# Will this change to a Trainium2 kernel pass its check?

The kernel runs 3 model parts in a row (falcon3, mt5d, qwen306) on the 8 cores of one Trainium2 chip. It is written with Tile and Bass and kept as a source tree under src/, which a build step joins into one file. The check builds it, runs it in the instruction-level simulator with the race detector on, and compares the outputs with a reference. The source before the change passes.

## The change

~~~diff
--- a/src/common/exchange.py
+++ b/src/common/exchange.py
@@ -33,6 +33,16 @@
             self.cc.remote_dma(slot(rank), src, remote_sem=sem, pid=target.pnc, routing_id=target.rid,
                                dma_engine_mask=route(arm, rank, 0))
         return sem, dst
+    def to_pair(self, dst, slot, src):
+        sem = self.free.pop(0)
+        for arm in self.tc.SwitchCoreId([mybir.EngineType.Pool], n=ARMS):
+            rank, count = arm.logical % 8, 0
+            for to in (rank ^ 1, rank):
+                target = core_of(arm, to)
+                self.cc.remote_dma(slot(rank % 2), src, remote_sem=sem, pid=target.pnc, routing_id=target.rid,
+                                   dma_engine_mask=route(arm, rank, to))
+                count += route(arm, to, rank).bit_count()
+            self.cc.wait_inc(sem, count, acquire=[dst])
     def first_has(self, *arrivals):
         for arm in self.tc.SwitchCoreId([mybir.EngineType.Pool], n=ARMS):
             if arm.logical % 8 == 0:
--- a/src/common/shards.py
+++ b/src/common/shards.py
@@ -1,8 +1,7 @@
 ALL = ("core_a", "core_b", "hbm")
-KV = ("core_a", "core_b")
 def spec():
     falcon3 = {
-        "falcon3_w_q": (None, ALL), "falcon3_w_k": (None, KV), "falcon3_w_v": (None, KV),
+        "falcon3_w_q": (None, ALL), "falcon3_w_k": (None, ALL), "falcon3_w_v": (None, ALL),
         "falcon3_w_o": (None, ALL), "falcon3_g_m": (ALL,),
         "falcon3_w_gate": (None, ALL), "falcon3_w_up": (None, ALL), "falcon3_w_down": (ALL, None),
     }
--- a/src/falcon3/attention.py
+++ b/src/falcon3/attention.py
@@ -35,11 +35,13 @@
         full = k.pe.transpose(b[:, 128 * j:128 * j + 128], p.p[t][:, 128 * j:128 * j + 128], c.ident[:])
     k.V.wait(k.P.up(full))
     turned = k.V.up(k.dve.tensor_copy(p.pT[t][:, 0:t + 1, :], b[:, 0:128 * (t + 1)].rearrange("p (j n) -> p j n", n=128)))
-    k.P.wait(turned, *p.v_in[:t + 1])
-    o = k.bank[4 + t]
+    k.P.wait(turned)
+    o, v = k.bank[4 + t], p.v2[:].rearrange("p i (t d) -> p i t d", t=2)
     for d in range(2):
-        for j in range(t + 1):
-            mm = k.pe.matmul(o[:, 128 * d:128 * d + 128], p.v[:, j, d::2], p.pT[t][:, j, :], start=j == 0, stop=j == t)
+        for i in range(2):
+            for j in range(t + 1):
+                mm = k.pe.matmul(o[64 * i:64 * i + 64, 128 * d:128 * d + 128], v[:, i, j, d::2], p.pT[t][:, j, :], start=j == 0, stop=j == t,
+                                 skip_group_check=True)
     line.wait(k.P.up(mm))
     return line.up(copy(p.mix[t][:], o[:, 0:256]))
 def second(k):
--- a/src/falcon3/front.py
+++ b/src/falcon3/front.py
@@ -46,7 +46,7 @@
     p.factors_in = norms.rsqrt(k, p.small[:, 0:2], p.small[:, 0:2], DIM, ssq)
 def plain_tables(k):
     p, c = k.f, k.c
-    b = k.bank[6].bitcast(BF16)
+    b = k.bank[3].bitcast(BF16)
     k.P.wait(c.rows_in)
     for i, src in enumerate((p.cos_rows, p.sin_rows)):
         for t in range(2):
@@ -64,58 +64,66 @@
     p = k.f
     k.V.wait(p.plain_in, *p.rbc_in)
     return k.V.up(k.dve.tensor_tensor(p.tables[:], p.plain[:], p.rbc[:].unsqueeze(1).to_broadcast([128, 2, 256]), ALU.mult))
-def project(k, name, bank, h):
+def project_q(k, h):
     p = k.f
-    w = getattr(p, "w" + name)
-    k.P.wait(p.w_in[name][h])
-    for j in range(8 * h, 8 * h + 8):
-        k.P.wait(p.xT_in[j // 4])
+    for j in range(8):
         for m in range(2):
-            mm = k.pe.matmul(k.bank[bank][:, 256 * m:256 * m + 256], w[:, j, 128 * m:128 * m + 128], p.xT[:, j, :],
-                             start=j == 0 and m == 0, stop=j == 15, skip_group_check=True)
+            mm = k.pe.matmul(k.bank[4][:, 256 * m:256 * m + 256], p.wq[h][:, j, 128 * m:128 * m + 128], p.xT[:, 8 * h + j, :],
+                             start=h == 0 and j == 0 and m == 0, stop=h == 1 and j == 7, skip_group_check=True)
     return k.P.up(mm)
-def project_v(k, h, t):
+def own_k(k):
     p = k.f
-    k.P.wait(p.w_in["v"][h], p.plain_in, p.rbc_in[0])
-    for j in range(8 * h, 8 * h + 8):
-        mm = k.pe.matmul(k.bank[6 + t][:, 0:256], p.xT[:, j, 128 * t:128 * t + 128], p.wv[:, j, :], start=j == 0, stop=j == 15)
+    for j in range(16):
+        k.P.wait(p.w_in["k"][j // 8], p.xT_in[j // 4])
+        mm = k.pe.matmul(k.bank[5][:, 0:256], p.wk[:, j, :], p.xT[:, j, :], start=j == 0, stop=j == 15)
+    k.V.wait(k.P.up(mm))
+    k.V.up(k.dve.tensor_copy(p.k_own[:], k.bank[5][:, 0:256]))
+def project_v(k):
+    p = k.f
+    for j in range(16):
+        for t in range(2):
+            mm = k.pe.matmul(k.bank[6][:, 128 * t:128 * t + 128], p.xT[:, j, 128 * t:128 * t + 128], p.wv[:, j, :], start=j == 0 and t == 0,
+                             stop=j == 15, skip_group_check=True)
     return k.P.up(mm)
-def take_v(k, t, full):
-    p = k.f
-    k.A.wait(full)
-    p.v_in.append(k.A.up(k.act.activation(p.v[:, t, :], k.bank[6 + t][:, 0:256], ACT.Copy, scale=p.small[:, t:t + 1])))
-def turn(k, bank, out, full, tables, ready, t, line, eng):
-    p, half = k.f, slice(128 * t, 128 * t + 128)
-    b = k.bank[bank][:].rearrange("p (h n) -> p h n", h=2)[:, :, half]
-    k.V.wait(full, ready)
-    k.dve.tensor_tensor(p.t1[:, :, half], b, tables[:, 0, half].unsqueeze(1).to_broadcast([128, 2, 128]), ALU.mult)
-    both = k.V.up(k.dve.tensor_tensor(p.t2[:, :, half], b, tables[:, 1, half].unsqueeze(1).to_broadcast([128, 2, 128]), ALU.mult))
+def send_k(k):
+    k.x.to_pair(k.f.k2[:], lambda i: k.f.k2[:, i, :], k.f.k_own[:])
+def send_v(k):
+    k.x.to_pair(k.f.v2[:], lambda i: k.f.v2[:, i, :], k.f.v_own[:].rearrange("p t d -> p (t d)"))
+def turn(k, src, out, ready, tables, temps, t, line, eng):
+    (t1, t2), half = temps, slice(128 * t, 128 * t + 128)
+    k.V.wait(*ready)
+    k.dve.tensor_tensor(t1[:, :, half], src[:, :, half], tables[:, 0, half].unsqueeze(1).to_broadcast([128, 2, 128]), ALU.mult)
+    both = k.V.up(k.dve.tensor_tensor(t2[:, :, half], src[:, :, half], tables[:, 1, half].unsqueeze(1).to_broadcast([128, 2, 128]), ALU.mult))
     line.wait(both)
-    eng.tensor_tensor(out[:, 0, half], p.t1[:, 0, half], p.t2[:, 1, half], ALU.subtract)
-    return line.up(eng.tensor_tensor(out[:, 1, half], p.t1[:, 1, half], p.t2[:, 0, half], ALU.add))
-def run(k):
-    p = k.f
+    eng.tensor_tensor(out[:, 0, half], t1[:, 0, half], t2[:, 1, half], ALU.subtract)
+    return line.up(eng.tensor_tensor(out[:, 1, half], t1[:, 1, half], t2[:, 0, half], ALU.add))
+def first(k):
     warm(k, 7, 5)
     transpose_x(k)
     token_factors(k)
-    project(k, "q", 4, 0)
-    project(k, "k", 5, 0)
+    own_k(k)
+def second(k):
+    p = k.f
+    v = project_v(k)
     plain_tables(k)
-    q = project(k, "q", 4, 1)
+    project_q(k, 0)
     factor_rows(k)
-    kk = project(k, "k", 5, 1)
-    p.q_in = [turn(k, 4, p.q, q, p.plain, p.plain_in, t, k.V, k.dve) for t in range(2)]
-    tables = factor_tables(k)
-    p.k_in = [turn(k, 5, p.k, kk, p.tables, tables, t, line, eng) for t, (line, eng) in enumerate(((k.V, k.dve), (k.G, k.pool)))]
-    project_v(k, 0, 0)
+    p.q_full = project_q(k, 1)
+    k.A.wait(v)
+    for t in range(2):
+        last = k.act.activation(p.v_own[:, t, :], k.bank[6][:, 128 * t:128 * t + 128], ACT.Copy, scale=p.small[:, t:t + 1])
+    k.A.up(last)
+def third(k):
+    p = k.f
+    tables, k2, q = [factor_tables(k)], p.k2, k.bank[4][:].rearrange("p (h n) -> p h n", h=2)
+    p.k_in = [turn(k, k2, p.k, tables, p.tables, p.temps[0], 0, k.V, k.dve)]
+    p.q_in = [turn(k, q, p.q, [p.q_full, p.plain_in], p.plain, p.temps[1], 0, k.V, k.dve)]
+    p.k_in.append(turn(k, k2, p.k, tables, p.tables, p.temps[0], 1, k.G, k.pool))
     exps = attention.scores(k, 0)
+    p.q_in.append(turn(k, q, p.q, [], p.plain, p.temps[1], 1, k.G, k.pool))
     rows = attention.weigh(k, 0, exps)
-    project_v(k, 0, 1)
-    ready = attention.maxima(k, 1)
-    p.v_in = []
-    take_v(k, 0, project_v(k, 1, 0))
-    exps = attention.exps(k, 1, ready)
-    attention.mixed(k, 0, rows, k.V, k.dve.tensor_copy)
+    warm(k, 7, 6)
+    attention.mixed(k, 0, rows, k.A, k.act.copy)
+    exps = attention.exps(k, 1, attention.maxima(k, 1))
     p.rows = attention.weigh(k, 1, exps)
-    take_v(k, 1, project_v(k, 1, 1))
 
--- a/src/falcon3/load.py
+++ b/src/falcon3/load.py
@@ -13,13 +13,11 @@
     return dst, src[:, lo:hi]
 def qkv(k):
     p = k.f
-    p.w_in = {"q": [], "k": [], "v": []}
-    for names in ("qk", "v"):
-        for h in range(2):
-            for n in names:
-                w = getattr(p, "w" + n)
-                src = k.ins["falcon3_w_" + n].rearrange("(p kt) n -> p kt n", kt=16)
-                p.w_in[n].append(k.w.load(w, w[:, 8 * h:8 * h + 8, :], src[:, 8 * h:8 * h + 8, :]))
+    wk, wv, wq = (k.ins["falcon3_w_" + n].rearrange("(p kt) n -> p kt n", kt=16) for n in "kvq")
+    p.w_in = {"k": [k.w.load(p.wk, p.wk[:, 8 * h:8 * h + 8, :], wk[:, 8 * h:8 * h + 8, :]) for h in range(2)]}
+    k.w.load(p.wv, p.wv[:], wv)
+    for h in range(2):
+        k.w.load(p.wq[h], p.wq[h][:], wq[:, 8 * h:8 * h + 8, :])
 def gain(k):
     p, b = k.f, k.batch[0]
     b.load(p.gain_raw, p.gain_raw[:], k.ins["falcon3_g_a"].rearrange("(p kt) -> p kt", p=128))
--- a/src/falcon3/plan.py
+++ b/src/falcon3/plan.py
@@ -8,7 +8,8 @@
         A = a.region("A")
         self.x_rows = A.take("f_x_rows", [128, 2, 2048], BF16, EARLY)
         self.xT = A.take("f_xT", [128, 16, 256], BF16, EARLY)
-        self.wq, self.wk, self.wv = (A.take(f"f_w{n}", [128, 16, 256], BF16, EARLY) for n in "qkv")
+        self.wq = [A.take(f"f_wq{h}", [128, 8, 256], BF16, EARLY) for h in range(2)]
+        self.wk, self.wv = (A.take(f"f_w{n}", [128, 16, 128], BF16, EARLY) for n in "kv")
         self.wo = A.take("f_wo", [128, 16, 256], BF16, (F_FRONT, F_WO2))
         B = a.region("B0"), a.region("B1")
         self.gate, self.up = ([r.take(f"f_{n}{g}", [128, 4, 1024], BF16, (F_FRONT, F_FFN)) for g in range(4)] for r, n in zip(B, ("gate", "up")))
@@ -27,13 +28,16 @@
             (144, M_SELF), (368, Q_FFN)))]
         self.junk = a.region("E", 8).take("f_junk", [128, 2048], BF16, EARLY)
         S = a.region("S", 0, 8)
-        self.q, self.k, self.v = (S.take(f"f_{n}", [128, 2, 256], BF16, (F_FRONT, F_ATT)) for n in "qkv")
+        self.q, self.k = (S.take(f"f_{n}", [128, 2, 256], BF16, (F_FRONT, F_ATT)) for n in "qk")
+        self.k2, self.v2 = (S.take(f"f_{n}2", [128, 2, 256], BF16, (F_FRONT, F_ATT)) for n in "kv")
         self.mix = [S.take(f"f_mix{t}", [128, 256], BF16, (F_ATT, F_WO2)) for t in range(2)]
         self.x_ownT = S.take("f_x_ownT", [128, 2, 256], BF16, (F_FRONT, F_WO2))
         self.rbc = S.take("f_rbc", [128, 256], F32, (F_FRONT, F_FFN2))
-        self.small = S.take("f_small", [128, 16], F32, (F_FRONT, F_FFN))
+        H = a.region("A", 46)
+        self.small = H.take("f_small", [128, 16], F32, (F_FRONT, F_FFN))
+        self.k_own, self.v_own = H.take("f_k_own", [128, 256], BF16, EARLY), H.take("f_v_own", [128, 2, 128], BF16, EARLY)
         F = a.region("S", 8, 9)
-        self.t1, self.t2 = (F.take(f"f_t{i}", [128, 2, 256], F32, EARLY) for i in (1, 2))
+        self.temps = [[r.take(f"f_{n}t{i}", [128, 2, 256], F32, EARLY) for i in range(2)] for n, r in (("k", F), ("q", a.region("E", 12)))]
         self.tables = F.take("f_tables", [128, 2, 256], F32, EARLY)
         self.cos_rows, self.sin_rows = (F.take(f"f_{n}_rows", [128, 2, 128], BF16, EARLY) for n in ("cos", "sin"))
         self.diag = F.take("f_diag", [128, 2, 128], F32, EARLY)
--- a/src/schedule.py
+++ b/src/schedule.py
@@ -29,7 +29,13 @@
         load.wo(k)
         load.gate_up(k, 0, "gate")
         k.c.make_rest(k)
-        front.run(k)
+        front.first(k)
+    front.send_k(k)
+    with Section(k):
+        front.second(k)
+    front.send_v(k)
+    with Section(k):
+        front.third(k)
     attention.send(k, 0)
     with Section(k):
         attention.second(k)
@@ -202,8 +208,8 @@
     m.l_norm = Columns(k, m_config.TILES, m_config.LEAD, m_config.DIM, m.l_sq, m.l_r)
     q.norm = Columns(k, q_config.TILES, q_config.SEQ, q_config.DIM, q.sq, q.r)
     k.turner = cache.Turner(k)
-    into = (*f.mix_all, *f.x1_all, f.ssq_all, f.x1_own, *f.part_in, m.h_all, m.r_all, m.part_in, m.l_in, m.next_in, q.sum1, q.sum2)
-    k.x = Exchange(k, 24, [t[:] for t in into] + [t[:, :] for t in (k.y0_all, k.y1_all)])
+    into = (f.k2, f.v2, *f.mix_all, *f.x1_all, f.ssq_all, f.x1_own, *f.part_in, m.h_all, m.r_all, m.part_in, m.l_in, m.next_in, q.sum1, q.sum2)
+    k.x = Exchange(k, 26, [t[:] for t in into] + [t[:, :] for t in (k.y0_all, k.y1_all)])
     with tc.manual_schedule():
         falcon3(k)
         mt5d(k)
~~~

## Review

The first hunk of the diff adds Exchange.to_pair. This read opens src/common/exchange.py, the file of that hunk. Which semaphores, slots and waits do the existing sends use, what does first_has do, and how are free semaphores counted?

~~~text
$ cat -n src/common/exchange.py | sed -n '1,75p'
1	from concourse import mybir
2	from concourse.libnrt import ArmIdentity, get_dma_mask_from_physical
3	ARMS = 128
4	def core_of(arm, rank):
5	    first = int(arm) - int(arm) % 8
6	    chip = [ArmIdentity(first + q, n=ARMS) for q in range(8)]
7	    return next(a.pa for a in chip if a.logical % 8 == rank)
8	def route(arm, source, target):
9	    return get_dma_mask_from_physical(core_of(arm, source).phys, core_of(arm, target).phys)
10	class Exchange:
11	    def __init__(self, k, sems, shared):
12	        self.tc = k.tc
13	        self.block = k.tc.collective(replica_groups=[list(range(8))], sems=sems, shared_outs=shared)
14	        self.cc = self.block.__enter__()
15	        self.free = list(self.cc.sems)
16	    def send(self, dst, src, late, **pattern):
17	        sem = self.free.pop(0)
18	        arrival = sem, self.cc.remote_dma_broadcast_einops(dst, src, remote_sem=sem, **pattern), dst
19	        if late:
20	            return arrival
21	        self.arrive(arrival)
22	    def arrive(self, arrival, block=False):
23	        sem, inc, dst = arrival
24	        self.cc.wait_inc(sem, inc, acquire=[dst], block_collective=block)
25	    def gather(self, dst, src, pattern, late=False):
26	        return self.send(dst, src, late, repeat=pattern)
27	    def scatter(self, dst, src, pattern):
28	        self.send(dst, src, False, rearrange=pattern)
29	    def to_first(self, dst, slot, src):
30	        sem = self.free.pop(0)
31	        for arm in self.tc.SwitchCoreId([mybir.EngineType.Pool], n=ARMS):
32	            rank, target = arm.logical % 8, core_of(arm, 0)
33	            self.cc.remote_dma(slot(rank), src, remote_sem=sem, pid=target.pnc, routing_id=target.rid,
34	                               dma_engine_mask=route(arm, rank, 0))
35	        return sem, dst
36	    def first_has(self, *arrivals):
37	        for arm in self.tc.SwitchCoreId([mybir.EngineType.Pool], n=ARMS):
38	            if arm.logical % 8 == 0:
39	                for sem, dst in arrivals:
40	                    self.cc.wait_inc(sem, sum(route(arm, r, 0).bit_count() for r in range(8)), acquire=[dst])
41	    def close(self):
42	        self.block.__exit__(None, None, None)
~~~

The existing sends each pop one semaphore; first_has announces the sum of route bit counts into rank 0, inside a SwitchCoreId that names Pool, while to_pair places its sends and its wait_inc in one switch. This read opens src/falcon3/front.py from the hunks. Who reads and writes banks 3, 6 and 7, x_rows, small and the junk tile before the change?

~~~text
$ cat -n src/falcon3/front.py | sed -n '1,80p'
1	from src.common import norms
2	from src.common.arena import BF16
3	from src.common.kernel import ACT, ALU
4	from src.common.warm import warm
5	from src.falcon3 import attention
6	from src.falcon3.config import DIM, SCALE
7	def transpose_x(k):
8	    p, c = k.f, k.c
9	    p.xT_in, free = [], {}
10	    for i in range(8):
11	        t, q = i // 4, i % 4
12	        b = k.bank[q].bitcast(BF16)
13	        k.P.wait(p.x_in[t], c.ident_in, free.get(q))
14	        for m in range(4):
15	            full = k.pe.transpose(b[:, 128 * m:128 * m + 128], p.x_rows[:, t, 4 * q + m::16], c.ident[:])
16	        full = k.P.up(full)
17	        out = p.xT[:, 4 * q:4 * q + 4, 128 * t:128 * t + 128]
18	        if i % 2 == 0:
19	            k.V.wait(full, p.gain_in)
20	            gain = p.gain[:, 4 * q:4 * q + 4].unsqueeze(2).to_broadcast([128, 4, 128])
21	            free[q] = k.V.up(k.dve.tensor_tensor(out, b[:, 0:512].rearrange("p (m n) -> p m n", m=4), gain, ALU.mult))
22	        else:
23	            k.A.wait(full, p.gain_in)
24	            for m in range(4):
25	                last = k.act.activation(out[:, m, :], b[:, 128 * m:128 * m + 128], ACT.Copy, scale=p.gain[:, 4 * q + m:4 * q + m + 1])
26	            free[q] = k.A.up(last)
27	        if t:
28	            p.xT_in.append(free[q])
29	def own_x(k):
30	    p = k.f
31	    b = k.bank[3].bitcast(BF16)
32	    k.P.wait(k.c.core_in)
33	    for m in range(2):
34	        for t in range(2):
35	            full = k.pe.transpose(b[:, 256 * m + 128 * t:256 * m + 128 * t + 128], p.x_own[:, t, m::2], k.c.ident[:])
36	    k.A.wait(k.P.up(full))
37	    k.V.wait(k.c.cols_in, k.A.up(k.act.copy(p.x_ownT[:], b[:, 0:512].rearrange("p (m n) -> p m n", m=2))))
38	    gain = k.c.col("falcon3_g_m").rearrange("p r m -> p (r m)").unsqueeze(2).to_broadcast([128, 2, 256])
39	    k.V.up(k.dve.tensor_tensor(p.x_gained[:], p.x_ownT[:], gain, ALU.mult))
40	def token_factors(k):
41	    p, ssq = k.f, None
42	    k.A.wait(k.c.ones_in)
43	    for t in range(2):
44	        k.A.wait(p.x_in[t], ssq)
45	        ssq = k.A.up(k.act.activation(p.junk[:], p.x_rows[:, t, :], ACT.Square, accum_out=p.small[:, t:t + 1]))
46	    p.factors_in = norms.rsqrt(k, p.small[:, 0:2], p.small[:, 0:2], DIM, ssq)
47	def plain_tables(k):
48	    p, c = k.f, k.c
49	    b = k.bank[6].bitcast(BF16)
50	    k.P.wait(c.rows_in)
51	    for i, src in enumerate((p.cos_rows, p.sin_rows)):
52	        for t in range(2):
53	            full = k.pe.transpose(b[:, 256 * i + 128 * t:256 * i + 128 * t + 128], src[:, t, :], c.ident[:])
54	    k.V.wait(k.P.up(full))
55	    out = p.plain[:].rearrange("p i (n t) -> p i t n", t=2)
56	    p.plain_in = k.V.up(k.dve.tensor_copy(out, b[:, 0:512].rearrange("p (i t n) -> p i t n", i=2, t=2)))
57	def factor_rows(k):
58	    p = k.f
59	    k.P.wait(k.c.ones_in, p.xT_in[2])
60	    p.rbc_in = [norms.across(k, p.rbc[:, 128 * t:128 * t + 128], p.small[:, t:t + 1], p.diag, k.bank[bank], t, p.factors_in)
61	                for t, bank in enumerate((7, 2))]
62	    p.scale_in = k.V.up(k.dve.tensor_scalar(p.small[:, 2:4], p.small[:, 0:2], SCALE, None, ALU.mult))
63	def factor_tables(k):
64	    p = k.f
65	    k.V.wait(p.plain_in, *p.rbc_in)
66	    return k.V.up(k.dve.tensor_tensor(p.tables[:], p.plain[:], p.rbc[:].unsqueeze(1).to_broadcast([128, 2, 256]), ALU.mult))
67	def project(k, name, bank, h):
68	    p = k.f
69	    w = getattr(p, "w" + name)
70	    k.P.wait(p.w_in[name][h])
71	    for j in range(8 * h, 8 * h + 8):
72	        k.P.wait(p.xT_in[j // 4])
73	        for m in range(2):
74	            mm = k.pe.matmul(k.bank[bank][:, 256 * m:256 * m + 256], w[:, j, 128 * m:128 * m + 128], p.xT[:, j, :],
75	                             start=j == 0 and m == 0, stop=j == 15, skip_group_check=True)
76	    return k.P.up(mm)
77	def project_v(k, h, t):
78	    p = k.f
79	    k.P.wait(p.w_in["v"][h], p.plain_in, p.rbc_in[0])
80	    for j in range(8 * h, 8 * h + 8):
~~~

The diff also moves tiles in src/falcon3/plan.py, into region A at 46 and region E at 12. This read opens that file from the hunks. Which tiles, lifetimes and offsets lie beside f_small, f_k_own, f_v_own, the q temporaries and f_junk?

~~~text
$ cat -n src/falcon3/plan.py | sed -n '1,75p'
1	from src.common.arena import BF16, F32
2	from src.falcon3.config import DOWN
3	from src.common.stages import F_ATT, F_DOWN, F_FFN, F_FFN2, F_FRONT, F_WO, F_WO2, M_CO, M_FFN, M_MID, M_OUT, M_QKV, M_SELF, Q_FFN, Q_OUT
4	EARLY = (F_FRONT, F_FRONT)
5	class Plan:
6	    def __init__(self, a):
7	        self.ffn_in = {}
8	        A = a.region("A")
9	        self.x_rows = A.take("f_x_rows", [128, 2, 2048], BF16, EARLY)
10	        self.xT = A.take("f_xT", [128, 16, 256], BF16, EARLY)
11	        self.wq, self.wk, self.wv = (A.take(f"f_w{n}", [128, 16, 256], BF16, EARLY) for n in "qkv")
12	        self.wo = A.take("f_wo", [128, 16, 256], BF16, (F_FRONT, F_WO2))
13	        B = a.region("B0"), a.region("B1")
14	        self.gate, self.up = ([r.take(f"f_{n}{g}", [128, 4, 1024], BF16, (F_FRONT, F_FFN)) for g in range(4)] for r, n in zip(B, ("gate", "up")))
15	        C = a.region("C")
16	        self.down_in = [[], [], []]
17	        self.down = [C.take(f"f_down{i}", [128, 8, 128 * (DOWN[i + 1] - DOWN[i])], BF16, (F_FFN, M_CO)) for i in range(3)]
18	        self.x_gained = a.region("C").take("f_x_gained", [128, 2, 256], F32, (F_FRONT, F_WO2))
19	        E = a.region("E")
20	        self.mix_all = [E.take(f"f_mix_all{t}", [128, 8, 256], BF16, (F_ATT, F_WO2)) for t in range(2)]
21	        self.x1_all = [E.take(f"f_x1_all{t}", [128, 8, 256], BF16, (F_WO, F_FFN2)) for t in range(2)]
22	        self.x1_own = E.take("f_x1_own", [128, 8, 64], BF16, (F_WO2, Q_FFN))
23	        self.ssq_all = E.take("f_ssq_all", [8, 256], F32, (F_WO, F_FFN))
24	        self.part_in = [a.region(r, at).take(f"f_part_in{i}", [128, 8, n], BF16, live) for i, (r, at, n, live) in enumerate((
25	            ("E", 0, 144, (F_DOWN, M_QKV)), ("A", 40, 368, (M_CO, Q_FFN))))]
26	        self.part = [a.region("E", 8 + 2.25 * i).take(f"f_part{i}", [128, 8, n], BF16, (F_DOWN, last)) for i, (n, last) in enumerate((
27	            (144, M_SELF), (368, Q_FFN)))]
28	        self.junk = a.region("E", 8).take("f_junk", [128, 2048], BF16, EARLY)
29	        S = a.region("S", 0, 8)
30	        self.q, self.k, self.v = (S.take(f"f_{n}", [128, 2, 256], BF16, (F_FRONT, F_ATT)) for n in "qkv")
31	        self.mix = [S.take(f"f_mix{t}", [128, 256], BF16, (F_ATT, F_WO2)) for t in range(2)]
32	        self.x_ownT = S.take("f_x_ownT", [128, 2, 256], BF16, (F_FRONT, F_WO2))
33	        self.rbc = S.take("f_rbc", [128, 256], F32, (F_FRONT, F_FFN2))
34	        self.small = S.take("f_small", [128, 16], F32, (F_FRONT, F_FFN))
35	        F = a.region("S", 8, 9)
36	        self.t1, self.t2 = (F.take(f"f_t{i}", [128, 2, 256], F32, EARLY) for i in (1, 2))
37	        self.tables = F.take("f_tables", [128, 2, 256], F32, EARLY)
38	        self.cos_rows, self.sin_rows = (F.take(f"f_{n}_rows", [128, 2, 128], BF16, EARLY) for n in ("cos", "sin"))
39	        self.diag = F.take("f_diag", [128, 2, 128], F32, EARLY)
40	        self.gain, self.gain_raw = F.take("f_gain", [128, 16], F32, EARLY), F.take("f_gain_raw", [128, 16], BF16, EARLY)
41	        W = a.region("S", 8, 8)
42	        self.x1f = [W.take(f"f_x1f{t}", [128, 2, 128], F32, (F_WO, F_FFN)) for t in range(2)]
43	        self.x1g = [W.take(f"f_x1g{t}", [128, 256], BF16, (F_WO, F_FFN)) for t in range(2)]
44	        self.sq = [W.take(f"f_sq{t}", [128, 256], BF16, (F_WO, F_WO2)) for t in range(2)]
45	        self.x1b = W.take("f_x1b", [128, 8, 64], BF16, (F_WO, F_FFN))
46	        self.ssq = W.take("f_ssq", [1, 256], F32, (F_WO, F_FFN))
47	        self.diag2 = W.take("f_diag2", [128, 2, 128], F32, (F_WO, F_FFN))
48	        T = a.region("S", 17, 4)
49	        self.p = [T.take(f"f_p{t}", [128, 256], BF16, (F_ATT, F_ATT)) for t in range(2)]
50	        self.pT = [T.take(f"f_pT{t}", [128, 2, 128], BF16, (F_ATT, F_ATT)) for t in range(2)]
51	        self.plain = a.region("S", 20).take("f_plain", [128, 2, 256], BF16, EARLY)
52	        self.x_own = a.region("S", 19).take("f_x_own", [128, 2, 256], BF16, (F_FRONT, F_ATT))
53	        self.hid = a.region("S", 0).take("f_hid", [128, 8, 256], BF16, (F_FFN, M_CO))
54	        self.act = [a.region("S", 4 + 3 * t).take(f"f_act{t}", [128, 256], F32, (F_FFN, F_FFN2)) for t in range(2)]
55	        self.glu = [a.region("S", 16 + 2 * t).take(f"f_glu{t}", [128, 2, 256], F32, (F_FFN, F_FFN2)) for t in range(2)]
56	        Y = a.region("S", 8, 5)
57	        self.y0T = Y.take("f_y0T", [128, 16, 32], BF16, (F_DOWN, Q_OUT))
58	        self.y0r = Y.take("f_y0r", [32, 2048], BF16, (M_OUT, Q_OUT))
~~~

The diff splits one Section of src/schedule.py into three with send_k and send_v between them. This read opens that file from the hunk. What stands inside the first Section, what follows it, and where do Section and the engine lines come from?

~~~text
$ cat -n src/schedule.py | sed -n '1,75p'
1	from src.common.consts import Consts
2	from src.common.exchange import Exchange
3	from src.common.kernel import Kernel
4	from src.common.lines import Section
5	from src.common.norms import Columns
6	from src.common.warm import warm
7	from src.falcon3 import attention, down, ffn, front, load, plan, reduce, wo
8	from src.mt5d import attention as m_attention, config as m_config, cross, ffn as m_ffn, lead, load as m_load, memory, out, plan as m_plan, qkv, reduce as m_reduce
9	from src.qwen306 import attention as q_attention, cache, config as q_config, ffn as q_ffn, load as q_load, plan as q_plan, qkv as q_qkv
10	LN_EXP, SILU, GELU = "natural_log_exp_and_others", "silu_and_others", "gelu_apprx_tanh_and_others"
11	def tables(k, name):
12	    k.act.preload_act_table_set(name)
13	def falcon3(k):
14	    p = k.f
15	    with Section(k):
16	        tables(k, LN_EXP)
17	        k.w.depth = 6
18	        load.x(k)
19	        k.c.make(k)
20	        load.gain(k)
21	        load.turn_rows(k)
22	        k.c.load(k)
23	        k.rank = k.pool.partition_id()
24	        load.own_x(k)
25	        k.c.load_core(k)
26	        load.qkv(k)
27	        k.sp_rank = k.sp.partition_id()
28	        k.head = k.sp_rank % m_config.ACTIVE
29	        load.wo(k)
30	        load.gate_up(k, 0, "gate")
31	        k.c.make_rest(k)
32	        front.run(k)
33	    attention.send(k, 0)
34	    with Section(k):
35	        attention.second(k)
36	    attention.send(k, 1)
37	    with Section(k):
38	        k.c.turn_cols(k, k.bank[6])
39	        front.own_x(k)
40	        warm(k, 4, 11)
41	    for t in range(2):
42	        with Section(k):
43	            if t == 0:
44	                k.w.hold_sent(p.mix[1])
45	                load.gate_up(k, 0, "up", 0, 1)
46	            wo.run(k, t)
47	        wo.send(k, t)
48	    with Section(k):
49	        wo.squares(k)
50	        wo.residual(k)
51	        warm(k, 4, 14)
52	    wo.send_squares(k)
53	    wo.send_residual(k)
54	    with Section(k):
55	        k.w.hold_sent(p.x1g[1])
56	        k.w.depth = 4
57	        load.gate_up(k, 0, "up", 1, 2)
58	        load.gate_up(k, 1)
59	        ffn.start(k)
60	        for group in (2, 3):
61	            load.gate_up(k, group)
62	        load.down(k, 0, 4)
63	        k.w.depth = 6
64	        ffn.finish(k, lambda: tables(k, SILU))
65	        down.first(k)
66	        down.product(k, (4, 5))
67	        m_load.self_attention(k)
68	        k.w.depth = 4
69	        load.down(k, 1, 4)
70	        load.down(k, 2, 4)
71	    down.send(k)
72	def mt5d(k):
73	    p = k.m
74	    with Section(k):
75	        qkv.masks(k)
~~~

The sends now stand between Sections, and small, k_own and v_own lie in region A from 46, where f_part_in1 starts at 40. Lines 38 to 40 of schedule.py run warm beside own_x. Section and the waits of the lines come from the imported src/common/lines.py, so this read opens it. How does a wait work across Sections, and what does Section reset?

~~~text
$ cat -n src/common/lines.py | sed -n '1,80p'
1	class Counter:
2	    def __init__(self, k, name):
3	        self.k, self.sem, self.n, self.base, self.clocks = k, k.tc.alloc_semaphore(name), 0, 0, {}
4	        k.counters.append(self)
5	    def up(self, ins, by=1, line=None):
6	        ins.then_inc(self.sem, by)
7	        self.n += by
8	        self.clocks[self.n] = dict(line.seen)
9	        return self, self.n
10	def implies(mark, other):
11	    (who, n), (c, m) = mark, other
12	    return n >= m if who is c else who.clocks[n].get(c, 0) >= m
13	class Line(Counter):
14	    def __init__(self, k, eng, name):
15	        super().__init__(k, name)
16	        self.eng, self.seen, self.name, self.open = eng, {}, name, set()
17	    def up(self, ins):
18	        mark = super().up(ins, 1, self)
19	        for touched in self.open:
20	            self.k.section.touch(mark, *touched)
21	        self.open = set()
22	        return mark
23	    def wait(self, *marks):
24	        for m in marks:
25	            if m is None:
26	                continue
27	            who, n = m
28	            if n > who.base and n > self.seen.get(who, 0):
29	                self.eng.wait_ge(who.sem, n - who.base)
30	                for c, v in (*who.clocks[n].items(), (who, n)):
31	                    self.seen[c] = max(v, self.seen.get(c, 0))
32	class Engine:
33	    def __init__(self, line):
34	        self.line = line
35	    def __getattr__(self, name):
36	        method, line = getattr(self.line.eng, name), self.line
37	        def call(*args, **kw):
38	            named = (("out" if i == 0 else "", a) for i, a in enumerate(args))
39	            for key, a in (*named, *kw.items()):
40	                if hasattr(a, "tensor"):
41	                    line.open.add((a.tensor.name, key in ("out", "accum_out")))
42	            return method(*args, **kw)
43	        return call
44	class Section:
45	    def __init__(self, k):
46	        self.k, self.done, self.last = k, {}, {}
47	    def __enter__(self):
48	        for c in self.k.counters:
49	            c.base = c.n
50	        self.body = self.k.tc.tile_critical(done=self.done)
51	        self.body.__enter__()
52	        self.k.section = self
53	        return self
54	    def touch(self, mark, name, writes):
55	        who, n = mark
56	        self.last.setdefault((name, writes), {})[who] = n
57	    def marks(self, name):
58	        found = dict(self.last.get((name, True), {}))
59	        if not (found and name in self.k.arena.constants):
60	            for who, n in self.last.get((name, False), {}).items():
61	                found[who] = max(n, found.get(who, 0))
62	        found = list(found.items())
63	        return [m for m in found if not any(implies(o, m) for o in found if o is not m)]
64	    def __exit__(self, *exc):
65	        if exc[0] is None:
66	            for c in self.k.counters:
67	                if c.n > c.base:
68	                    self.done[c.sem, c.n - c.base] = []
69	                assert not getattr(c, "open", None), f"{c.name}: no mark behind the uses of {c.open}"
70	            for name in dict.fromkeys(name for name, _ in self.last):
71	                for who, n in self.marks(name):
72	                    self.done.setdefault((who.sem, n - who.base), []).append(self.k.arena.tensors[name][:])
73	        self.k.section = None
74	        return self.body.__exit__(*exc)
~~~

The plan places tiles by region and offset, but region starts and sizes are not in the lines read. This grep follows the calls to region from plan.py. Which other tiles start in regions A, E and S, at what offset, and where are the regions sized?

~~~text
$ grep -rnE 'region\(|class (Arena|Region)|REGIONS|stages|regions|F_FRONT, |EARLY' src
src/qwen306/plan.py:2:from src.common.stages import F_FFN2, M_CO, M_FFN, M_SELF, Q_ATT, Q_FFN, Q_OUT, Q_QKV
src/qwen306/plan.py:6:        B = a.region("B1")
src/qwen306/plan.py:9:        self.kT = a.region("A", 24).take("q_kT", [128, 16, 512], BF16, (M_CO, Q_ATT))
src/qwen306/plan.py:10:        C = a.region("C")
src/qwen306/plan.py:12:        self.sum1 = a.region("X").take("q_sum1", [128, 8, 128], BF16, (M_CO, Q_OUT))
src/qwen306/plan.py:13:        self.sum2 = a.region("B0", 29.5).take("q_sum2", [128, 8, 128], BF16, (M_CO, Q_OUT))
src/qwen306/plan.py:14:        A = a.region("A")
src/qwen306/plan.py:21:        E = a.region("E", 0, 8)
src/qwen306/plan.py:44:        S = a.region("S", 13, 5)
src/common/stages.py:1:F_FRONT, F_ATT, F_WO, F_WO2, F_FFN, F_FFN2, F_DOWN, F_DOWN2 = range(8)
src/common/arena.py:3:REGIONS = {"K": 7, "A": 48, "B0": 32, "B1": 32, "C": 32, "D": 15, "E": 18, "S": 21, "X": 2.5}
src/common/arena.py:11:class Arena:
src/common/arena.py:13:        self.nc, self.total = nc, int(sum(REGIONS.values()) * KIB)
src/common/arena.py:29:    def region(self, name, at=0.0, size=None):
src/common/arena.py:30:        names = list(REGIONS)
src/common/arena.py:31:        start = int(sum(REGIONS[n] for n in names[:names.index(name)]) * KIB)
src/common/arena.py:32:        end = start + int(REGIONS[name] * KIB)
src/common/arena.py:35:class Region:
src/common/consts.py:4:from src.common.stages import END, F_FRONT
src/common/consts.py:7:LIFE = (F_FRONT, END)
src/common/consts.py:18:        region = k.arena.region("K")
src/mt5d/plan.py:2:from src.common.stages import F_DOWN, F_DOWN2, F_FFN2, F_FRONT, M_CO, M_CROSS, M_FFN, M_OUT, M_QKV, M_SELF, Q_ATT, Q_QKV
src/mt5d/plan.py:6:        A = a.region("A", 24, 15)
src/mt5d/plan.py:9:        D = a.region("D")
src/mt5d/plan.py:11:            setattr(self, n, D.take("m_" + n, [128, 6, 128], BF16, (F_FRONT, M_CROSS)))
src/mt5d/plan.py:13:            setattr(self, n, D.take("m_" + n, [128, 768], BF16, (F_FRONT, M_CO)))
src/mt5d/plan.py:14:        self.ck = D.take("m_ck", [128, 640], BF16, (F_FRONT, M_CROSS))
src/mt5d/plan.py:15:        self.cv = D.take("m_cv", [128, 5, 128], BF16, (F_FRONT, M_CROSS))
src/mt5d/plan.py:16:        B = a.region("B0")
src/mt5d/plan.py:39:        S = a.region("S", 4, 4)
src/mt5d/plan.py:50:        S = a.region("S", 13, 8)
src/mt5d/plan.py:56:        S = a.region("S", 13, 8)
src/falcon3/plan.py:3:from src.common.stages import F_ATT, F_DOWN, F_FFN, F_FFN2, F_FRONT, F_WO, F_WO2, M_CO, M_FFN, M_MID, M_OUT, M_QKV, M_SELF, Q_FFN, Q_OUT
src/falcon3/plan.py:4:EARLY = (F_FRONT, F_FRONT)
src/falcon3/plan.py:8:        A = a.region("A")
src/falcon3/plan.py:9:        self.x_rows = A.take("f_x_rows", [128, 2, 2048], BF16, EARLY)
src/falcon3/plan.py:10:        self.xT = A.take("f_xT", [128, 16, 256], BF16, EARLY)
src/falcon3/plan.py:11:        self.wq, self.wk, self.wv = (A.take(f"f_w{n}", [128, 16, 256], BF16, EARLY) for n in "qkv")
src/falcon3/plan.py:12:        self.wo = A.take("f_wo", [128, 16, 256], BF16, (F_FRONT, F_WO2))
src/falcon3/plan.py:13:        B = a.region("B0"), a.region("B1")
(66 lines in all)
~~~

The rest of src/falcon3/front.py is replaced by the diff, and the mixed step is called from it. This read opens src/falcon3/attention.py from the hunk. Which banks do scores, maxima, exps, weigh and mixed use, which waits guard q, k and v, and where does send stand?

~~~text
$ cat -n src/falcon3/attention.py | sed -n '1,60p'
1	from src.common.arena import BF16
2	from src.common.kernel import ACT, ALU, X
3	def maxima(k, t):
4	    p, c = k.f, k.c
5	    n = 128 * (t + 1)
6	    b = k.bank[t]
7	    k.P.wait(p.q_in[t], *p.k_in[:t + 1])
8	    for d in range(2):
9	        k.pe.matmul(b[:, 0:n], p.q[:, d, 128 * t:128 * t + 128], p.k[:, d, 0:n], start=d == 0, stop=d == 1)
10	    mm = k.pe.matmul(b[:, n - 128:n], c.ident[:], c.causal[:], start=False, stop=True, skip_group_check=True)
11	    m = p.small[:, 4 + 4 * t:5 + 4 * t]
12	    k.V.wait(k.P.up(mm))
13	    k.V.wait(k.V.up(k.dve.reduce_max(m, b[:, 0:n], X)))
14	    return k.V.up(k.dve.tensor_scalar(m, m, p.small[:, 2 + t:3 + t], -1.0, ALU.mult, ALU.mult))
15	def exps(k, t, ready):
16	    p = k.f
17	    n = 128 * (t + 1)
18	    m, r = (p.small[:, i + 4 * t:i + 1 + 4 * t] for i in (4, 5))
19	    k.A.wait(ready)
20	    return k.A.up(k.act.activation(p.p[t][:, 0:n], k.bank[t][:, 0:n], ACT.Exp, bias=m, scale=p.small[:, 2 + t:3 + t], accum_out=r))
21	def scores(k, t):
22	    return exps(k, t, maxima(k, t))
23	def weigh(k, t, exps):
24	    p = k.f
25	    n = 128 * (t + 1)
26	    r = p.small[:, 5 + 4 * t:6 + 4 * t]
27	    k.V.wait(exps)
28	    k.V.wait(k.V.up(k.dve.reciprocal(r, r)))
29	    return k.V.up(k.dve.tensor_scalar(p.p[t][:, 0:n], p.p[t][:, 0:n], r, None, ALU.mult))
30	def mixed(k, t, rows, line, copy):
31	    p, c = k.f, k.c
32	    b = k.bank[2 + t].bitcast(BF16)
33	    k.P.wait(rows)
34	    for j in range(t + 1):
35	        full = k.pe.transpose(b[:, 128 * j:128 * j + 128], p.p[t][:, 128 * j:128 * j + 128], c.ident[:])
36	    k.V.wait(k.P.up(full))
37	    turned = k.V.up(k.dve.tensor_copy(p.pT[t][:, 0:t + 1, :], b[:, 0:128 * (t + 1)].rearrange("p (j n) -> p j n", n=128)))
38	    k.P.wait(turned, *p.v_in[:t + 1])
39	    o = k.bank[4 + t]
40	    for d in range(2):
41	        for j in range(t + 1):
42	            mm = k.pe.matmul(o[:, 128 * d:128 * d + 128], p.v[:, j, d::2], p.pT[t][:, j, :], start=j == 0, stop=j == t)
43	    line.wait(k.P.up(mm))
44	    return line.up(copy(p.mix[t][:], o[:, 0:256]))
45	def second(k):
46	    mixed(k, 1, k.f.rows, k.A, k.act.copy)
47	def send(k, t):
48	    k.x.gather(k.f.mix_all[t][:], k.f.mix[t][:], "R p f -> S p R f")
~~~

Line 28 of lines.py drops a wait on a mark of an earlier Section, so the new cuts leave the xT, weight and bank waits to the done lists of lines 64 to 72. This read opens src/common/kernel.py, which schedule.py imports. What carries weight loads, and how are banks and engines named?

~~~text
$ cat -n src/common/kernel.py | sed -n '1,80p'
1	import concourse.bass as bass
2	from concourse import mybir
3	from src.common.arena import BF16, Arena
4	from src.common.lines import Engine, Line
5	from src.common.stream import Batch, Stream
6	ACT = mybir.ActivationFunctionType
7	ALU = mybir.AluOpType
8	X = mybir.AxisListType.X
9	ds = bass.ds
10	class Kernel:
11	    def __init__(self, tc, ins, outs):
12	        self.tc, self.nc, self.ins, self.outs = tc, tc.nc, ins, outs
13	        self.counters, self.section = [], None
14	        nc = tc.nc
15	        self.P, self.A, self.V, self.G, self.S = (Line(self, e, n) for e, n in (
16	            (nc.tensor, "pe"), (nc.scalar, "act"), (nc.vector, "dve"), (nc.gpsimd, "pool"), (nc.sync, "sp")))
17	        self.pe, self.act, self.dve, self.pool = (Engine(line) for line in (self.P, self.A, self.V, self.G))
18	        self.sp = nc.sync
19	        self.arena = Arena(nc)
20	        self.bank = self.arena.bank
21	        self.w = Stream(self)
22	        self.batch = [Batch(self, f"c{i}", line) for i, line in enumerate((self.A, self.A, self.G))]
23	        self.y0_all = nc.dram_tensor("y0_all", [256, 2048], BF16)
24	        self.y1_all = nc.dram_tensor("y1_all", [192, 768], BF16)
~~~

The Section body is tile_critical(done=...), printed in lines.py line 50, and the answer on lost waits rests on it. This grep follows that name into the libraries. Where is tile_critical defined?

~~~text
$ grep -rnE 'tile_critical|critical.*done|def wait_inc|def collective|def remote_dma\b|def SwitchCoreId' lib/concourse
(library or docs, not printed)
~~~

kernel.py lines 15 to 22 put the lines of pe, act, dve and pool in Engine wrappers and hand weight loads to a Stream; the load counters are not in those lines. The grep pointed to lib/concourse/tile_rust.pyi line 849 for tile_critical. What order does a done entry give to a later Section that reads a tensor, and what must be listed?

~~~text
$ cat -n lib/concourse/tile_rust.pyi | sed -n '845,924p'
(library or docs, not printed)
~~~

kernel.py line 5 imports Stream and Batch from src/common/stream.py, and the diff drops the PE waits on p.w_in for v and q. This read opens that file. Which counter and touch does each load carry, so that a done entry can cover wv and wq in the second Section, and what do depth and hold_sent wait on?

~~~text
$ cat -n src/common/stream.py | sed -n '1,75p'
1	from src.common.lines import Counter
2	DEPTH = 6
3	class Stream:
4	    def __init__(self, k):
5	        self.k, self.line = k, k.S
6	        self.slots = [Counter(k, f"w{i}") for i in range(DEPTH)]
7	        self.depth, self.marks, self.held = 4, [], []
8	    def load(self, tensor, dst, src):
9	        slot = self.slots[len(self.marks) % DEPTH]
10	        self.line.wait((slot, slot.n))
11	        if len(self.marks) >= self.depth:
12	            self.line.wait(self.marks[-self.depth])
13	        mark = slot.up(self.line.eng.dma_start(out=dst, in_=src), 16, self.line)
14	        self.marks.append(mark)
15	        for touched in ((tensor.name, True), *self.held):
16	            self.k.section.touch(mark, *touched)
17	        self.held = []
18	        return mark
19	    def hold(self, *marks):
20	        self.line.wait(*marks)
21	    def hold_sent(self, tensor):
22	        sp = self.line.eng
23	        sp.clobber_nop([sp.lower_ap(tensor[:])])
24	        self.held.append((tensor.name, True))
25	class Batch:
26	    def __init__(self, k, name, line):
27	        self.k, self.count, self.tensors, self.line = k, Counter(k, name), set(), line
28	    def load(self, tensor, dst, src):
29	        self.count.up(self.line.eng.dma_start(out=dst, in_=src), 16, self.line)
30	        self.tensors.add(tensor.name)
31	    def close(self):
32	        mark = (self.count, self.count.n)
33	        for name in self.tensors:
34	            self.k.section.touch(mark, name, True)
35	        return mark
~~~

stream.py lines 13 to 16 touch each loaded tensor with its slot mark; the stub in tile_rust.pyi gave no rule for done. In plan.py f_rbc moves to 6 KiB in S and lives until F_FFN2. Which tiles of other models live from F_FFN2, does the arena assert overlaps, and how is hbm ordered?

~~~text
$ grep -rnE 'F_FFN2|assert |raise |[Mm]esh|"hbm"|def warm|def across|def take|tile_size|tile_position|range\(3 \* |S = a.region' src
src/qwen306/plan.py:2:from src.common.stages import F_FFN2, M_CO, M_FFN, M_SELF, Q_ATT, Q_FFN, Q_OUT, Q_QKV
src/qwen306/plan.py:7:        self.v_past = B.take("q_v_past", [128, 16, 4, 128], BF16, (F_FFN2 + 1, Q_ATT))
src/qwen306/plan.py:8:        self.k_rows = [B.take(f"q_k_rows{h}", [128, 4, 4, 128], BF16, (F_FFN2 + 1, Q_QKV)) for h in range(4)]
src/qwen306/plan.py:44:        S = a.region("S", 13, 5)
src/qwen306/qkv.py:5:def take_x(k, A):
src/common/stages.py:1:F_FRONT, F_ATT, F_WO, F_WO2, F_FFN, F_FFN2, F_DOWN, F_DOWN2 = range(8)
src/common/warm.py:1:def warm(k, bank, count):
src/common/arena.py:21:        assert at % 32 == 0 and end <= self.total, (name, at, end)
src/common/arena.py:24:            assert apart, f"{name} {at}..{end} {live} meets {other} {lo}..{hi} {span}"
src/common/arena.py:38:    def take(self, name, shape, dtype, live):
src/common/arena.py:41:        assert self.at <= self.end, f"{name}: region over by {self.at - self.end}"
src/common/lines.py:69:                assert not getattr(c, "open", None), f"{c.name}: no mark behind the uses of {c.open}"
src/common/shards.py:1:ALL = ("core_a", "core_b", "hbm")
src/common/norms.py:6:def across(k, out, col, diag, bank, t, after):
src/mt5d/plan.py:2:from src.common.stages import F_DOWN, F_DOWN2, F_FFN2, F_FRONT, M_CO, M_CROSS, M_FFN, M_OUT, M_QKV, M_SELF, Q_ATT, Q_QKV
src/mt5d/plan.py:17:        self.gate = B.take("m_gate", [128, 6, 256], BF16, (F_FFN2, M_FFN))
src/mt5d/plan.py:18:        self.up = B.take("m_up", [128, 6, 256], BF16, (F_FFN2, M_FFN))
src/mt5d/plan.py:19:        self.down = B.take("m_down", [128, 2, 768], BF16, (F_FFN2, M_FFN))
src/mt5d/plan.py:39:        S = a.region("S", 4, 4)
src/mt5d/plan.py:50:        S = a.region("S", 13, 8)
src/mt5d/plan.py:56:        S = a.region("S", 13, 8)
src/mt5d/memory.py:30:def take_values(k, bank, lo, hi, line, copy):
src/mt5d/out.py:24:def take(k, bank, x):
src/build.py:87:            assert isinstance(n.ctx, ast.Load) and n.lineno == n.end_lineno, f"{at}: not supported"
src/falcon3/front.py:83:def take_v(k, t, full):
src/falcon3/plan.py:3:from src.common.stages import F_ATT, F_DOWN, F_FFN, F_FFN2, F_FRONT, F_WO, F_WO2, M_CO, M_FFN, M_MID, M_OUT, M_QKV, M_SELF, Q_FFN, Q_OUT
src/falcon3/plan.py:21:        self.x1_all = [E.take(f"f_x1_all{t}", [128, 8, 256], BF16, (F_WO, F_FFN2)) for t in range(2)]
src/falcon3/plan.py:29:        S = a.region("S", 0, 8)
src/falcon3/plan.py:33:        self.rbc = S.take("f_rbc", [128, 256], F32, (F_FRONT, F_FFN2))
src/falcon3/plan.py:54:        self.act = [a.region("S", 4 + 3 * t).take(f"f_act{t}", [128, 256], F32, (F_FFN, F_FFN2)) for t in range(2)]
src/falcon3/plan.py:55:        self.glu = [a.region("S", 16 + 2 * t).take(f"f_glu{t}", [128, 2, 256], F32, (F_FFN, F_FFN2)) for t in range(2)]
~~~

The grep answered three points: F_FFN2 lifetimes of other models appear on B0 tiles, arena.py line 24 asserts overlaps, and the hbm line is the last axis of ALL in shards.py line 1. It did not show the body of warm or the core order of the mesh.

## Verdict

1. The change halves the K and V projections per core, exchanges halves with rank^1 and cuts the front into three Sections. 2. Memory: in S, rbc moves to 6..7 KiB, between f_act0 at 4 and f_act1 at 7 (plan.py 54). In A, wo ends at 40 and small starts at 46. The q temps lie at E 12..16, junk at 8..12, the k temps in S from 8. arena.py 24 asserts overlaps. 3. Lost waits: lines.py 28 drops marks of earlier Sections; lines 64-72 hand touched tensors to done, and stream.py 15-16 touches wq, wv. How Tile enforces done was not read; likely sound. 4. Bank 4: V reads both q halves before it writes pT; mixed(0) waits on turned before its matmuls. Pool reads the temps behind both. 5. Halves of k: maxima(0) reads half 0 while Pool writes half 1; maxima(1) waits on both. 6. Counts: each send pops its own semaphore, and the count sums route bits from rank^1 and rank, matching the two senders. Both sends precede the wait, so the pair cannot block each other. 7. Values: column 2m+d of v lies in half m//64, matching output rows 64*i; K shard i holds dims 128*i+p. hbm is the last axis, so likely rank parity; this order was not read. 8. Open: the semaphore limit at 26, matmul output at partition 64 and hbm order. The heaviest risk is item 3; it likely holds, so the kernel passes.

Forecast: passes.

## The check

~~~text
tile_stack_falcon3_mt5d_qwen306.py: 42 modules, 1831 lines
Relative error of output 0 in the simulator: 4.665e-03
Relative error of output 1 in the simulator: 7.507e-03
Relative error of output 2 in the simulator: 7.596e-03
1 passed
~~~

## What the pass rests on

The check passed; hbm order, the semaphore limit and partition 64 gave no error. The count in to_pair is what orders readers of k2 and v2 after the partner's half. Where does lib/concourse/tile.py define wait_inc?

~~~text
$ grep -rnE 'def wait_inc|def remote_dma|acquire|all arrivals|total' lib/concourse/tile.py
(library or docs, not printed)
~~~

The grep pointed to the wait_inc docstring in lib/concourse/tile.py from line 727, with totals named at line 757. This read opens it. What happens when the count announced is smaller than what the two senders deliver, and which accesses does acquire order?

~~~text
$ cat -n lib/concourse/tile.py | sed -n '727,806p'
(library or docs, not printed)
~~~

The docstring answered that, once peers have written a buffer and the wait names it in acquire, accesses to it that come later on the same core are held until the announced arrivals are in, and that where arms announce different totals on a slot, a dependent behind the join waits for the largest of them, one inside an arm for that arm's own; it did not say what too small a count does. In to_pair the count sums both senders. What does the check report when it holds the last sender's bits alone?

The summed count in Exchange.to_pair makes the readers of k2 and v2 wait for the transfers of both senders, the partner rank^1 and the core itself. With assignment in place of addition, the count keeps the route bits of the last sender, the core itself, while both senders still increment the one semaphore. Arrivals from either sender can then meet the wait, so a reader may start before the partner's half lies in its slot. The race detector should likely report the semaphore wait that different increments can meet.

~~~diff
--- a/src/common/exchange.py
+++ b/src/common/exchange.py
@@ -41,7 +41,7 @@
                 target = core_of(arm, to)
                 self.cc.remote_dma(slot(rank % 2), src, remote_sem=sem, pid=target.pnc, routing_id=target.rid,
                                    dma_engine_mask=route(arm, rank, to))
-                count += route(arm, to, rank).bit_count()
+                count = route(arm, to, rank).bit_count()
             self.cc.wait_inc(sem, count, acquire=[dst])
     def first_has(self, *arrivals):
         for arm in self.tc.SwitchCoreId([mybir.EngineType.Pool], n=ARMS):
~~~

The check should likely report a semaphore race: a SemaphoreRace on the collective semaphore of to_pair, where the wait of the k2 reader can be met by increments of either sender; likely no deadlock and no refusal by the build.

~~~text
tile_stack_falcon3_mt5d_qwen306.py: 42 modules, 1831 lines
E   concourse.bass_interp.WorkerFailure: Worker process crashed during simulation: 3 (exit code 1), 5 (exit code 1), 6 (exit code 1), 7 (exit code 1), 8 (exit code 1)
E   Worker 3 raised RuntimeError: Attempt to read data for sbuf tensor timed_kernel/f_k2_141 (id: 54) accessed memory that's partially uninitialized [len(self.mem_ids) = 199]
E   caused by RuntimeError: in instruction I-1370: OpDebugInfo(OpDebugInfoData { op_name: None, tensorizer_id: None, filename: Some("tile_stack_falcon3_mt5d_qwen306.py"), lineno: Some(88), bass_funcname: Some("common_lines__Engine.__getattr__.<locals>.call"), kernel_name: Some("test_tile_stack_falcon3_mt5d_qwen306:timed_kernel"), 
E   (The other workers' errors are in this exception's `raised`, and on stderr.)
1 failed
~~~

## Why

In src/common/exchange.py, to_pair sends each core's half to rank^1 and to itself on one semaphore, and announces the route bits of both senders as one sum, with dst acquired. With the sum the check passed. With the bits of the last sender alone, the core itself, it failed: worker 3 read f_k2_141 while it was partially uninitialized. That bears out the count for k2; the runs do not isolate v2, the cuts between Sections, the banks or the new places in memory.

The try slipped in forecasting a SemaphoreRace. The printed error came from the check on the bytes a read finds, not from the race detector.

In these runs a count summed over all senders to a buffer held, as in first_has before the change, and a count that left out the partner failed.

Read before the verdict: src/common/exchange.py:1-75, src/falcon3/front.py:1-80, src/falcon3/plan.py:1-75, src/schedule.py:1-75, src/common/lines.py:1-80, src/falcon3/attention.py:1-60, src/common/kernel.py:1-80, lib/concourse/tile_rust.pyi:845-924, src/common/stream.py:1-75.
